# Will this change to a Trainium2 kernel pass its check?

The kernel runs 3 model parts in a row (sdxl, openelm, qwen317) on the 8 cores of one Trainium2 chip. It is written with Tile and Bass and kept as a source tree under src/, which a build step joins into one file. The check builds it, runs it in the instruction-level simulator with the race detector on, and compares the outputs with a reference. The source before the change passes.

## The change

~~~diff
--- a/src/common/stream.py
+++ b/src/common/stream.py
@@ -3,6 +3,11 @@
     return w.rearrange("(k p) n -> p k n", p=p)
 def runs(w, groups, tiles):
     return w.rearrange("(g p j) n -> p g j n", g=groups, j=tiles)
+def in_columns(tensor, part, source, n=2):
+    width = source.shape[-1] // n
+    return [(tensor, part[..., width * i:width * i + width], source[..., width * i:width * i + width]) for i in range(n)]
+def by_row(tensor, part, source):
+    return [(tensor, part[:, :, j], source[:, :, j]) for j in range(source.shape[2])]
 class Stream:
     def __init__(self, k, loads):
         self.k, self.loads, self.i = k, loads, 0
--- a/src/openelm/loads.py
+++ b/src/openelm/loads.py
@@ -1,13 +1,13 @@
-from src.common.stream import runs, tiles
+from src.common.stream import by_row, in_columns, runs, tiles
 def loads(k):
     t, ins = k.t, k.ins
     by_run = lambda w: w.rearrange("p (g j) n -> p g j n", j=3)
-    out = {"e_qkv": [(t["e_wq"], by_run(t["e_wq"][:]), runs(ins["openelm_w_q"], 4, 3))]}
+    out = {"e_qkv": by_row(t["e_wq"], by_run(t["e_wq"][:]), runs(ins["openelm_w_q"], 4, 3))}
     out["e_qkv"] += [(t["e_wkv"], by_run(t["e_wkv"][:, a]), runs(ins["openelm_w_" + n], 4, 3)) for a, n in enumerate("kv")]
     wo = tiles(ins["openelm_w_o"])
-    out["e_wo"] = [(t["e_wo"], t["e_wo"][:, 3 * i:3 * i + 3, :], wo[:, 3 * i:3 * i + 3, :]) for i in range(2)]
+    out["e_wo"] = in_columns(t["e_wo"], t["e_wo"][:], wo)
     out["e_up"] = [(t["e_w" + n[0]], by_run(t["e_w" + n[0]][:]), runs(ins["openelm_w_" + n], 4, 3)) for n in ("gate", "up")]
     w = ins["openelm_w_down"]
-    out["e_down"] = [(t["e_wdn"], t["e_wdn"][:, 0:3, :], tiles(w[0:384, :])), (t["e_wdn"], t["e_wdn"][0:64, 3, :], w[384:448, :])]
+    out["e_down"] = in_columns(t["e_wdn"], t["e_wdn"][:, 0:3, :], tiles(w[0:384, :])) + [(t["e_wdn"], t["e_wdn"][0:64, 3, :], w[384:448, :])]
     return out
 
--- a/src/qwen317/loads.py
+++ b/src/qwen317/loads.py
@@ -1,13 +1,13 @@
-from src.common.stream import runs
+from src.common.stream import by_row, in_columns, runs
 def loads(k):
     t, ins = k.t, k.ins
     out = {}
-    for i in range(4):
+    for i in range(2):
         for n in ("gate", "up"):
-            w, dst = runs(ins["qwen317_w_" + n], 4, 4), t["q_w" + n[0]]
-            out.setdefault(f"q_{n}{i // 2}", []).append((dst, dst[:, 4 * i:4 * i + 4, :], w[:, i]))
+            w, dst = runs(ins["qwen317_w_" + n], 4, 4), t["q_w" + n[0]][:].rearrange("p (g j) n -> p g j n", j=4)
+            out[f"q_{n}{i}"] = by_row(t["q_w" + n[0]], dst[:, 2 * i:2 * i + 2], w[:, 2 * i:2 * i + 2])
     w = ins["qwen317_w_down"].rearrange("(a p b) n -> a p b n", a=2, b=3)
     for a in range(2):
-        out[f"q_down{a}"] = [(t["q_wdn"], t["q_wdn"][:, 3 * a:3 * a + 3, :], w[a])]
+        out[f"q_down{a}"] = in_columns(t["q_wdn"], t["q_wdn"][:, 3 * a:3 * a + 3, :], w[a])
     return out
 
--- a/src/sdxl/loads.py
+++ b/src/sdxl/loads.py
@@ -1,5 +1,5 @@
 import concourse.bass as bass
-from src.common.stream import runs, tiles
+from src.common.stream import in_columns, runs, tiles
 from src.sdxl.config import KT_MEM
 from src.sdxl.cross_kv import RUN
 def loads(k):
@@ -13,14 +13,14 @@
     out["ckv"] += [(t["s_wckv"], t["s_wckv"][:, i].rearrange("p (g j) n -> p g j n", j=RUN), runs(ins[n], KT_MEM // RUN, RUN))
                    for i, n in enumerate(("sdxl_w_ck", "sdxl_w_cv"))]
     wo, dst = ins["sdxl_w_o"], t["s_wo"]
-    out["wo"] = [(dst, dst[:, 0:2, :], tiles(wo[0:256, :])), (dst, dst[0:64, 2, :], wo[256:320, :])]
+    out["wo"] = in_columns(dst, dst[:, 0:2, :], tiles(wo[0:256, :])) + [(dst, dst[0:64, 2, :], wo[256:320, :])]
     for n in ("cq", "co"):
         w, dst = tiles(ins["sdxl_w_" + n]), t["s_w" + n]
         for i in range(2):
-            out[f"w{n}{i}"] = [(dst, dst[:, 5 * i:5 * i + 5, :], w[:, 5 * i:5 * i + 5, :])]
+            out[f"w{n}{i}"] = in_columns(dst, dst[:, 5 * i:5 * i + 5, :], w[:, 5 * i:5 * i + 5, :])
     for n in ("gate", "up"):
         dst, w = t["s_w" + n[0]], tiles(ins["sdxl_w_" + n])
         out[n] = [(dst, dst[:, 5 * i:5 * i + 5, :], w[:, 5 * i:5 * i + 5, :]) for i in range(2)]
-    out["down"] = [(t["s_wdn"], t["s_wdn"][:], tiles(ins["sdxl_w_down"]))]
+    out["down"] = in_columns(t["s_wdn"], t["s_wdn"][:], tiles(ins["sdxl_w_down"]))
     return out
 
~~~

## Review

The diff adds in_columns and by_row to src/common/stream.py, just above the class Stream, and recuts a number of the load lists into other slices, most of these lists into more triples. The read begins at that hunk: how does Stream turn a list of triples into DMA instructions, on which queue, and does anything there count or order the triples?

~~~text
$ cat -n src/common/stream.py | sed -n '1,60p'
1	RING = 6
2	def tiles(w, p=128):
3	    return w.rearrange("(k p) n -> p k n", p=p)
4	def runs(w, groups, tiles):
5	    return w.rearrange("(g p j) n -> p g j n", g=groups, j=tiles)
6	class Stream:
7	    def __init__(self, k, loads):
8	        self.k, self.loads, self.i = k, loads, 0
9	        self.sems = [k.tc.alloc_semaphore(f"stream{i}") for i in range(RING)]
10	    def issue(self, done, steps):
11	        sp, counts = self.k.sp, [0] * RING
12	        for step in steps:
13	            for tensor, part, source in self.loads[step]:
14	                r = self.i % RING
15	                if counts[r]:
16	                    sp.wait_ge(self.sems[r], counts[r])
17	                sp.dma_start(out=part, in_=source).then_inc(self.sems[r], 16)
18	                counts[r] += 16
19	                done.setdefault((self.sems[r], counts[r]), []).append(tensor[:])
20	                self.i += 1
21	        return self.sems[r], counts[r]
22	    def go(self, *steps, sent=()):
23	        k, done = self.k, {}
24	        with k.tc.tile_critical(name="stream_" + steps[0], done=done):
25	            for name in sent:
26	                k.sp.clobber_nop([k.sp.lower_ap(k.t[name][:])])
27	            last = self.issue(done, steps)
28	            done[last].extend(k.t[name][:] for name in sent)
~~~

Lines 10 to 21 show that each triple takes one of six semaphores in turn, that a second triple on a semaphore first waits for the earlier count, and that counts restart at zero in each issue while self.i carries on. Stream.go passes done to tile_critical. Which lines of src/ call go, and with which steps and sent names, so that the triples per critical can be counted?

~~~text
$ grep -rnE '\.go\(|Stream\(|loads\(|tile_critical|stream\.(sems|issue|i)\b|RING' src
src/sdxl/attn.py:98:            source.go((0, 0, 0, 3, 3, 3, 2, 3, 2, 0)[u])
src/sdxl/loads.py:5:def loads(k):
src/qwen317/loads.py:2:def loads(k):
src/schedule.py:14:    return Stream(k, s_loads.loads(k) | e_loads.loads(k) | q_loads.loads(k))
src/schedule.py:18:        stream.go("x", "qkv")
src/schedule.py:19:        stream.go("ckv", "wo", "wcq0", "wcq1", "wco0")
src/schedule.py:28:        stream.go("wco1", "gate", "up", sent=["opS0", "opS1a", "opS1b", "ckvS"])
src/schedule.py:31:        setup.burst(k, "small_tables", k.pool, tables.small_loads(k))
src/schedule.py:32:        stream.go("down", "e_qkv", "e_wo", sent=["h3S"])
src/schedule.py:36:        stream.go("e_up", "q_gate0", sent=["rsS0", "rsS1", "rsS2", "rsS3a", "rsS3b"])
src/schedule.py:39:        stream.go("q_gate1", "e_down", sent=["e_kvS"])
src/schedule.py:42:        stream.go("q_up0", "q_up1", "q_down0", sent=["e_hS"])
src/schedule.py:49:        stream.go("q_down1", sent=["q_hS"])
src/common/stream.py:1:RING = 6
src/common/stream.py:9:        self.sems = [k.tc.alloc_semaphore(f"stream{i}") for i in range(RING)]
src/common/stream.py:11:        sp, counts = self.k.sp, [0] * RING
src/common/stream.py:14:                r = self.i % RING
src/common/stream.py:24:        with k.tc.tile_critical(name="stream_" + steps[0], done=done):
src/common/order.py:53:    with k.tc.tile_critical(name=name, done=done):
src/common/setup.py:14:    with k.tc.tile_critical(name=name, done={(sem, 16 * len(loads)): [t[:] for t in tensors.values()]}):
src/common/setup.py:19:    burst(k, "small_first", k.act, consts.small_loads(k, 0))
src/common/setup.py:21:    burst(k, "small", k.pool, own_rows(k) + consts.small_loads(k, 1))
src/common/consts.py:70:def small_loads(k, group):
src/openelm/tables.py:5:def small_loads(k):
src/openelm/loads.py:2:def loads(k):
~~~

The last result put the eight calls of stream.go in src/schedule.py, lines 18 to 49, with their steps and sent names. What stands between these calls, which computations follow each critical, and how do the sent tiles tie the stream on sp to the exchanges?

~~~text
$ cat -n src/schedule.py | sed -n '1,60p'
1	from src.common import consts, setup
2	from src.common.order import section
3	from src.common.stream import Stream
4	from src.openelm import attn as e_attn, ffn as e_ffn, hand_over, loads as e_loads, plan as e_plan, qkv as e_qkv, tables
5	from src.qwen317 import ffn as q_ffn, intake as q_intake, loads as q_loads, plan as q_plan
6	from src.sdxl import attn, ffn, loads as s_loads, plan as s_plan, qkv, rows
7	STEPS = ["setup", "s_self", "s_ckv", "s_mix", "s_oproj", "s_cq", "s_rows", "s_ag", "s_ffn", "s_rs", "e_in", "e_kv", "e_attn", "e_ag", "e_ffn", "e_rs",
8	         "q_in", "q_ag", "q_ffn", "q_rs", "q_sum", "end"]
9	def plan(k):
10	    for table in (consts.REGIONS, s_plan.REGIONS, e_plan.REGIONS, q_plan.REGIONS):
11	        k.t.place_all(table)
12	    for table in (s_plan.BANKS, e_plan.BANKS, q_plan.BANKS):
13	        k.t.plan_banks(table)
14	    return Stream(k, s_loads.loads(k) | e_loads.loads(k) | q_loads.loads(k))
15	def run(k):
16	    stream = plan(k)
17	    with k.tc.manual_schedule():
18	        stream.go("x", "qkv")
19	        stream.go("ckv", "wo", "wcq0", "wcq1", "wco0")
20	        setup.load_first(k)
21	        with section(k, "constants") as s:
22	            consts.make(s)
23	        qkv.run(k)
24	        qkv.exchange(k)
25	        setup.load(k)
26	        attn.run(k)
27	        attn.exchange(k)
28	        stream.go("wco1", "gate", "up", sent=["opS0", "opS1a", "opS1b", "ckvS"])
29	        rows.run(k)
30	        ffn.gather(k)
31	        setup.burst(k, "small_tables", k.pool, tables.small_loads(k))
32	        stream.go("down", "e_qkv", "e_wo", sent=["h3S"])
33	        ffn.run(k)
34	        ffn.exchange(k)
35	        hand_over.finish(k)
36	        stream.go("e_up", "q_gate0", sent=["rsS0", "rsS1", "rsS2", "rsS3a", "rsS3b"])
37	        with e_qkv.exchange(k):
38	            hand_over.run(k)
39	        stream.go("q_gate1", "e_down", sent=["e_kvS"])
40	        e_attn.run(k)
41	        e_ffn.gather(k)
42	        stream.go("q_up0", "q_up1", "q_down0", sent=["e_hS"])
43	        with e_ffn.exchange(k):
44	            e_ffn.run(k)
45	        q_intake.run(k)
46	        q_ffn.gather(k)
47	        q_intake.own_out(k)
48	        q_intake.send_out(k)
49	        stream.go("q_down1", sent=["q_hS"])
50	        hand_over.store_out(k)
51	        q_intake.store_out(k)
52	        q_ffn.run(k)
53	        q_ffn.exchange(k)
54	        q_ffn.finish(k)
~~~

The place of the stream calls in src/schedule.py is known from the grep of go. The diff changes the slices written into several weight tiles, so their declared shapes decide coverage: where in src/ are those tiles declared, and with what shapes, pools and dtypes?

~~~text
$ grep -rnE 'e_wq|e_wkv|e_wo|e_wdn|q_wg|q_wu|q_wdn|s_wo|s_wcq|s_wco|s_wdn|s_wckv|q_w"|s_w"' src
src/sdxl/cross_kv.py:19:            inst = s.pe.eng.matmul(self.ps.rearrange("p (a n) -> p a n", a=2), t["memT"][:, kk, :], t["s_wckv"][:, :, kk, :], start=kk == 0, stop=kk == KT_MEM - 1)
src/sdxl/cross.py:29:                inst = s.pe.eng.matmul(ps[:, b, :], t["s_wcq"][:, kk, col:col + 128], t["h2T"][:, kk, :], start=kk == 0, stop=kk == KT - 1)
src/sdxl/cross.py:78:    s.ready(pe, pe.n, t["s_wcq"])
src/sdxl/attn.py:80:                inst = s.pe.eng.matmul(ps[:, 0:width], t["mixS"][0:rows, i, 128 * m:128 * m + 128], t["s_wo"][0:rows, i, a:a + width], start=i == 0, stop=i == 2)
src/sdxl/attn.py:118:        s.finished(s.pe, "qT", "kTo", "kTr", "qT2", "kTo2", "kTr2", "vo", "vr", "P", "PT", "ident", "mixS", "s_wo", "memT", "s_wckv")
src/sdxl/rows.py:49:            n = project(s, sums, lambda i: t["cmT"][:, i, :], lambda i: t["s_wco"][:, i, :], range(a, b), first=False, last=b == KT)
src/sdxl/rows.py:54:        s.finished(s.pe, "opR", "sumF", "xr", "rows6", "lanes2", "resid", "identf", "ident", "pair2", "h2T", "s_wco", "ckR", "cqT", "ckT",
src/sdxl/plan.py:18:    ("s_wckv", 19200, [128, 2, 16, 160], BF16, "setup", "s_self"),
src/sdxl/plan.py:19:    ("s_wo", 29440, [128, 3, 1280], BF16, "setup", "s_self"),
src/sdxl/plan.py:22:    ("s_wcq", 60160, [128, 10, 1280], BF16, "setup", "s_cq"),
src/sdxl/plan.py:23:    ("s_wco", 85760, [128, 10, 1280], BF16, "setup", "s_rows"),
src/sdxl/plan.py:26:    ("s_wdn", 111360, [128, 5, 1280], BF16, "s_mix", "s_ffn"),
src/sdxl/ffn.py:46:        partial_sums(s, banks, lambda i, m: t["hid"][:, i, 128 * m:128 * m + 128], lambda i: t["s_wdn"][:, i, :], range(HIDDEN), ready,
src/sdxl/ffn.py:48:        s.finished(s.pe, "ident", "h3Ra", "h3Rb", "s_wg", "s_wu", "s_wdn", "hid")
src/sdxl/loads.py:11:    out["qkv"] = [(t["s_w" + n], t["s_w" + n][:].rearrange("p (g j) n -> p g j n", j=2), runs(ins["sdxl_w_" + n], 5, 2)) for n in "kvq"]
src/sdxl/loads.py:13:    out["ckv"] += [(t["s_wckv"], t["s_wckv"][:, i].rearrange("p (g j) n -> p g j n", j=RUN), runs(ins[n], KT_MEM // RUN, RUN))
src/sdxl/loads.py:15:    wo, dst = ins["sdxl_w_o"], t["s_wo"]
src/sdxl/loads.py:18:        w, dst = tiles(ins["sdxl_w_" + n]), t["s_w" + n]
src/sdxl/loads.py:22:        dst, w = t["s_w" + n[0]], tiles(ins["sdxl_w_" + n])
src/sdxl/loads.py:24:    out["down"] = [(t["s_wdn"], t["s_wdn"][:], tiles(ins["sdxl_w_down"]))]
src/qwen317/plan.py:8:    ("q_wg", 0, [128, 16, 768], BF16, "s_rs", "q_ffn"),
src/qwen317/plan.py:9:    ("q_wu", 24576, [128, 16, 768], BF16, "e_ag", "q_ffn"),
src/qwen317/plan.py:10:    ("q_wdn", 105472, [128, 6, 2048], BF16, "e_ag", "q_ffn"),
src/qwen317/ffn.py:29:            for ps, w in zip(banks[2 * a:2 * a + 2], ("q_wg", "q_wu")):
src/qwen317/ffn.py:48:    part = lambda n, steps, **ends: accumulate(s, banks[n], lambda i: t["q_hid"][:, i, :], lambda i: t["q_wdn"][:, i, 512 * n:512 * n + 512],
src/qwen317/ffn.py:64:        s.early(s.pe, reads=("q_wg", "q_wu"), writes=(k.pair[0], k.pair[1]))
src/qwen317/ffn.py:70:        s.finished(s.pe, t["q_hT"], t["q_wg"], t["q_wu"], t["q_hn"], t["q_hid"], t["q_wdn"], t["ident"])
src/qwen317/loads.py:7:            w, dst = runs(ins["qwen317_w_" + n], 4, 4), t["q_w" + n[0]]
src/qwen317/loads.py:11:        out[f"q_down{a}"] = [(t["q_wdn"], t["q_wdn"][:, 3 * a:3 * a + 3, :], w[a])]
src/schedule.py:32:        stream.go("down", "e_qkv", "e_wo", sent=["h3S"])
src/openelm/attn.py:49:            inst = pe.eng.matmul(p[32 * q:32 * q + 32, :], t["e_mT"][:, i, :], t["e_wo"][:, i, 384 * q:384 * q + 384], start=False, stop=i == 5)
src/openelm/attn.py:60:        s.finished(s.pe, *(t[x] for x in ("e_qT", "kvR", "ident", "identf", "pair4", "e_mask", "e_v", "e_P", "e_PT", "e_mT", "e_wo", "resid", "e_xn", "ste")), *k.pair)
src/openelm/hand_over.py:19:        s.early(s.pe, reads=("e_wq", "e_wkv"))
src/openelm/hand_over.py:24:        s.finished(s.pe, *(t[x] for x in ("ident", "pair4", "y0", "e_hT", "e_wq", "e_wkv", "e_rot", "e_xn", "ste")), *k.pair)
src/openelm/plan.py:11:    ("e_wq", 25600, [128, 12, 768], BF16, "s_ag", "e_in"),
src/openelm/plan.py:12:    ("e_wkv", 44032, [128, 2, 12, 192], BF16, "s_ag", "e_in"),
src/openelm/plan.py:13:    ("e_wo", 53248, [128, 6, 1536], BF16, "s_ag", "e_attn"),
src/openelm/plan.py:16:    ("e_wdn", 93184, [128, 4, 1536], BF16, "e_kv", "e_ffn"),
src/openelm/ffn.py:43:        partial_sums(s, banks, lambda a, m: t["e_hid"][0:ROWS[a], a, 128 * m:128 * m + 128], lambda a: t["e_wdn"][0:ROWS[a], a, :],
src/openelm/ffn.py:45:        s.finished(s.pe, "ident", "e_hRa", "e_hRb", "e_wg", "e_wu", "e_wdn", "e_hid")
(45 lines in all)
~~~

src/schedule.py lines 18 to 49 gave the order of the criticals and the declarations show e_wq as [128, 12, 768] and q_wg as [128, 16, 768]. How reader waits follow from a done table with several keys is open. Which lines of lib/concourse define tile_critical and handle done?

~~~text
$ grep -rnE 'tile_critical|\bdone\b|Ellipsis|sem_clear|clear_sem' lib/concourse
(library or docs, not printed)
~~~

That search pointed to lib/concourse/tile_rust.pyi line 849, where tile_critical takes done as a dict from a semaphore and count to access patterns. Following Stream.go line 24, the read asks: what does the docstring say of several counts on one semaphore, of resets between criticals, and of waits inside the body?

~~~text
$ cat -n lib/concourse/tile_rust.pyi | sed -n '845,915p'
(library or docs, not printed)
~~~

The stub at that place holds the signature alone and does not show what happens with several counts on one semaphore or with resets. The rules may stand in prose, so the question for docs/ is: which lines describe tile_critical, its done table, and the clearing of its semaphores?

~~~text
$ grep -rnE 'tile_critical|done=|\bdone\[|`done`' docs
(library or docs, not printed)
~~~

The search pointed to lines 118 to 160 of 02-tile.md. On done=, line 147 there says that a tile listed under more than one key counts as finished only when every one of those values has been reached, and that listed values are relative to the entry of the section. The next read asks: what do those lines require of body waits, of sections that share a semaphore, and of several DMAs in flight?

~~~text
$ cat -n docs/trainium-docs/programming-models/02-tile.md | sed -n '118,176p'
(library or docs, not printed)
~~~

Lines 147 and 157 of that page settle the count for done=: listed values are relative to the section's entry, a tile listed under more than one key needs all of them, and the body's own increment of a listed semaphore waits for the total of the section before it (line 174 excepts increments from other cores). in_columns indexes with an ellipsis. Does lib/concourse show access patterns accepting an ellipsis or any limit on it?

~~~text
$ grep -rnE '[Ee]llipsis|EllipsisType|\[\.\.\.,|def __getitem__' lib/concourse
(library or docs, not printed)
~~~

Lines 605, 617 and 691 of lib/concourse/kernels/tile_matmul.py, each in one arm of a conditional, index ap with an ellipsis and a key, so that form exists; whether it holds for the slices of in_columns was not shown. Readers run in sections of src/common/order.py, found with the tile_critical grep: how do ready, early and finished there make an engine wait for a whole weight tile, and could a partial load pass them?

~~~text
$ cat -n src/common/order.py | sed -n '1,75p'
1	from contextlib import contextmanager
2	from concourse import mybir
3	class Lane:
4	    def __init__(self, name, eng, sem):
5	        self.name, self.eng, self.sem = name, eng, sem
6	        self.start()
7	    def start(self):
8	        self.n, self.seen = 0, {}
9	    def did(self, inst):
10	        inst.then_inc(self.sem, 1)
11	        self.n += 1
12	        return self.n
13	    def wait(self, lane, n=None):
14	        n = lane.n if n is None else n
15	        if self.seen.get(lane.name, 0) < n:
16	            self.eng.wait_ge(lane.sem, n)
17	            self.seen[lane.name] = n
18	    def copy(self, out, src, scale=None):
19	        if self.name == "act":
20	            return self.did(self.eng.copy(out, src) if scale is None else self.eng.activation(out, src, mybir.ActivationFunctionType.Copy, scale=scale))
21	        if scale is None:
22	            return self.did(self.eng.tensor_copy(out, src))
23	        return self.did(self.eng.tensor_scalar(out=out, in0=src, scalar1=scale, scalar2=None, op0=mybir.AluOpType.mult))
24	    def take(self, pe, n, out, src, scale=None):
25	        self.wait(pe, n)
26	        return self.copy(out, src, scale)
27	class Section:
28	    def __init__(self, k, done):
29	        self.k, self.done, self.last, self.sealed = k, done, [], []
30	        self.pe, self.act, self.dve, self.pool = (k.lanes[n] for n in ("pe", "act", "dve", "pool"))
31	        for lane in k.lanes.values():
32	            lane.start()
33	    def ready(self, lane, n, *tensors):
34	        self.done.setdefault((lane.sem, n), []).extend(t[:] for t in tensors)
35	    def finished(self, lane, *tensors):
36	        self.last.append((lane, [self.k.t[t] if isinstance(t, str) else t for t in tensors]))
37	    def early(self, lane, reads=(), writes=()):
38	        for nop, tensors in ((lane.eng.keepalive_nop, reads), (lane.eng.clobber_nop, writes)):
39	            if tensors:
40	                nop([lane.eng.lower_ap((self.k.t[t] if isinstance(t, str) else t)[:]) for t in tensors])
41	    def seal(self, *lanes):
42	        self.sealed += lanes
43	    def close(self):
44	        for lane in self.sealed:
45	            mark = self.k.t["seal_" + lane.name]
46	            lane.did(lane.eng.copy(mark[:], self.k.t["epsc"][0:1, 0:1]) if lane.name == "act" else lane.eng.memset(mark[:], 0.0))
47	            self.finished(lane, mark)
48	        for lane, tensors in self.last:
49	            self.ready(lane, lane.n, *tensors)
50	@contextmanager
51	def section(k, name):
52	    done = {}
53	    with k.tc.tile_critical(name=name, done=done):
54	        s = Section(k, done)
55	        yield s
56	        s.close()
~~~

Lines 33 to 40 and 50 to 56 show that sections list whole tiles with done, and early names whole tiles. Stream.issue now blocks sp more often: which lines of src/ put other instructions on sp, or wait on it?

~~~text
$ grep -rnE '\bsp\b|nc\.sync|clobber_nop|alloc_semaphore|handshake' src
src/qwen317/intake.py:41:            k.sp.dma_start(out=out[q, h], in_=t["y1R"][rows])
src/qwen317/ffn.py:99:    for i, queue in enumerate((k.sp, k.act)):
src/common/stream.py:9:        self.sems = [k.tc.alloc_semaphore(f"stream{i}") for i in range(RING)]
src/common/stream.py:11:        sp, counts = self.k.sp, [0] * RING
src/common/stream.py:16:                    sp.wait_ge(self.sems[r], counts[r])
src/common/stream.py:17:                sp.dma_start(out=part, in_=source).then_inc(self.sems[r], 16)
src/common/stream.py:26:                k.sp.clobber_nop([k.sp.lower_ap(k.t[name][:])])
src/common/order.py:38:        for nop, tensors in ((lane.eng.keepalive_nop, reads), (lane.eng.clobber_nop, writes)):
src/common/setup.py:12:    sem = k.tc.alloc_semaphore(name)
src/common/kernel.py:10:        self.pe, self.act, self.dve, self.pool, self.sp = tc.nc.tensor, tc.nc.scalar, tc.nc.vector, tc.nc.gpsimd, tc.nc.sync
src/common/kernel.py:13:        self.lanes = {n: Lane(n, e, tc.alloc_semaphore("lane_" + n)) for n, e in
src/common/kernel.py:15:        self.pid, self.on_pool = tc.nc.sync.partition_id(), None
src/openelm/hand_over.py:34:            k.sp.dma_start(out=out[c, h], in_=t["y0R"][rows])
~~~

Besides Stream, the grep shows stores at src/qwen317/intake.py line 41 and src/openelm/hand_over.py line 34, plus a queue loop at src/qwen317/ffn.py line 99. Bytes inside one section remain: src/openelm/plan.py places e_wq at 25600, e_wkv at 44032 and e_wo at 53248, but where do e_wg and e_wu lie relative to q_wg at 0 with 24576 bytes?

~~~text
$ cat -n src/openelm/plan.py | sed -n '1,45p'
1	from src.common.arena import F32, BF16
2	BANKS = {
3	    "e_intake": [("picked", (0,), ()), ("small", (1,), ()), ("turned", (2,), ()), ("spare", (7,), ())],
4	    "e_qkv": [("products", (4, 5), ()), ("kv_turned", (3,), ()), ("q_turned", (6,), ())],
5	    "e_attn": [("scores", (0, 1, 2), ()), ("turned", (3, 4, 5), ()), ("values", (6,), ()), ("spare", (7,), ()), ("mixed", (6,), ("values",)),
6	               ("sums", (0,), ("scores",)), ("small", (1,), ("scores",)), ("rows_turned", (2,), ("scores",))],
7	    "e_ffn": [("spare", (7,), ()), ("ring", tuple(range(8)), ("spare",))],
8	    "e_sum": [("sums", (0,), ()), ("spare", (4,), ())],
9	}
10	REGIONS = [
11	    ("e_wq", 25600, [128, 12, 768], BF16, "s_ag", "e_in"),
12	    ("e_wkv", 44032, [128, 2, 12, 192], BF16, "s_ag", "e_in"),
13	    ("e_wo", 53248, [128, 6, 1536], BF16, "s_ag", "e_attn"),
14	    ("e_wg", 71680, [128, 12, 448], BF16, "s_rs", "e_ffn"),
15	    ("e_wu", 82432, [128, 12, 448], BF16, "s_rs", "e_ffn"),
16	    ("e_wdn", 93184, [128, 4, 1536], BF16, "e_kv", "e_ffn"),
17	    ("e_tab", 207360, [96, 4, 5, 32], F32, "s_ffn", "e_in"),
18	    ("e_mask", 209920, [128, 256], BF16, "s_ffn", "e_attn"),
19	    ("e_cs", 210688, [96, 2, 32], BF16, "s_ag", "s_ffn"),
20	    ("e_g", 210816, [96, 2, 64], BF16, "s_ag", "s_ffn"),
21	    ("e_iq", 211072, [128, 1], F32, "s_ag", "s_ffn"),
22	    ("e_ik", 206080, [128, 256], BF16, "s_ffn", "s_ffn"),
23	    ("kvR", 139776, [128, 8, 3, 32], BF16, "e_kv", "e_attn"),
24	    ("e_hRa", 150528, [128, 8, 192], BF16, "e_ag", "e_ffn"),
25	    ("e_hRb", 153600, [128, 8, 192], BF16, "e_ag", "e_ffn"),
26	    ("e_rsRa", 156672, [128, 1536], BF16, "e_rs", "q_in"),
27	    ("e_rsRb", 159744, [128, 1536], BF16, "e_rs", "q_in"),
28	    ("y1R", 61440, [128, 8, 384], BF16, "e_ffn", "end"),
29	    ("ste", 132352, [128, 32], F32, "e_in", "q_in"),
30	    ("e_xn", 177152, [128, 384], BF16, "e_in", "e_attn"),
31	    ("e_hT", 178176, [128, 12, 32], BF16, "e_in", "e_in"),
32	    ("e_q5", 179200, [96, 5, 64], F32, "e_in", "e_in"),
33	    ("e_tmp", 180480, [96, 4, 5, 32], F32, "e_in", "e_in"),
34	    ("e_rot", 183040, [96, 6, 64], BF16, "e_in", "e_in"),
35	    ("e_kvS", 183808, [128, 96], BF16, "e_in", "e_kv"),
36	    ("e_qT", 184064, [64, 3, 128], BF16, "e_in", "e_attn"),
37	    ("e_v", 184832, [128, 3, 2, 64], BF16, "e_attn", "e_attn"),
38	    ("e_P", 185600, [128, 3, 256], BF16, "e_attn", "e_attn"),
39	    ("e_sq", 187392, [96, 5, 64], F32, "e_in", "e_in"),
40	    ("e_PT", 187392, [128, 3, 2, 128], BF16, "e_attn", "e_attn"),
41	    ("e_mT", 188928, [128, 6, 32], BF16, "e_attn", "e_attn"),
42	    ("e_hS", 189440, [128, 12, 32], BF16, "e_attn", "e_ag"),
43	    ("e_hid", 190208, [128, 4, 256], BF16, "e_ffn", "e_ffn"),
44	    ("e_sil", 192512, [128, 2, 256], BF16, "e_ffn", "e_ffn"),
45	    ("e_rsS0", 194560, [128, 1536], BF16, "e_ffn", "e_rs"),
~~~

The plan puts e_wg at 71680 and e_wu at 82432, away from q_wg, which ends at 24576, so e_up and q_gate0 share no bytes. Coverage, ring counts, reader waits and sp order come out sound on the lines read; the build's acceptance of the new slices stays open. Does the changed kernel pass the check?

## Verdict

1. The change recuts weight loads by column halves or by run row j. The order of steps, sent tiles and placements stay.
2. Coverage: in_columns gives two disjoint halves of the last dimension, 640 of 1280, 768 of 1536, 1024 of 2048; by_row gives each j of the same rearranged view on both sides. q_gate0 and q_gate1 keep groups 0-1 and 2-3. The e_wdn and s_wo remainder rows remain loaded.
3. Ring: more triples share six semaphores. src/common/stream.py lines 15-18 wait for the earlier count before reuse, so a count belongs to one DMA. By 02-tile.md line 157, with done= Tile keeps track of a listed semaphore's value up to the close of the context, raises a constant wait_ge in the body by what the semaphore held when the section began, and makes an increment wait for the full count of the section before it (line 174 excepts increments from other cores), which covers self.i carrying on.
4. Readers: line 19 lists the whole tile under each piece's key; 02-tile.md line 147 requires all keys. Sections in src/common/order.py list whole tiles too, so no piece is missed.
5. Deadlock weighs most: sp now blocks more often. The added waits are for DMAs already issued on sp; the stores at intake.py line 41 and hand_over.py line 34 are merely delayed. No new cycle appears.
6. Memory: e_wg starts at 71680, q_wg ends at 24576; no placement changes.
7. Open: build acceptance of ellipsis slices. tile_matmul.py lines 605, 617 and 691 use that form, so acceptance is likely.

Forecast: passes.

## The check

~~~text
tile_stack_sdxl_openelm_qwen317.py: 41 modules, 1706 lines
Relative error of output 0 in the simulator: 4.892e-03
Relative error of output 1 in the simulator: 6.229e-03
Relative error of output 2 in the simulator: 7.329e-03
1 passed
~~~

## What the pass rests on

The changed kernel passed, with relative errors from 4.892e-03 to 7.329e-03 on the three outputs. The recut lists put more triples on six semaphores, and the wait at lines 15 and 16 of the listing of src/common/stream.py keeps one DMA per semaphore in flight inside a section. How does the check respond when that wait is taken away and nothing else is altered?

The wait in Stream.issue, lines 15 and 16 of that listing, guards the meaning of each listed count: value 16 on a ring semaphore belongs to the first DMA of the section on it, because the second DMA starts after that value is reached. Without the wait, two DMAs on one semaphore can be in flight together within a section such as the one for down, e_qkv and e_wo, which holds nine triples. A wait for the first count can then be met by increments of either DMA, so the race detector should likely report a semaphore race.

~~~diff
--- a/src/common/stream.py
+++ b/src/common/stream.py
@@ -17,8 +17,6 @@
         for step in steps:
             for tensor, part, source in self.loads[step]:
                 r = self.i % RING
-                if counts[r]:
-                    sp.wait_ge(self.sems[r], counts[r])
                 sp.dma_start(out=part, in_=source).then_inc(self.sems[r], 16)
                 counts[r] += 16
                 done.setdefault((self.sems[r], counts[r]), []).append(tensor[:])
~~~

The build accepts the kernel, and the simulator's race detector stops the run with SemaphoreRace on one of the stream semaphores, likely in the first section that holds more than six triples.

~~~text
tile_stack_sdxl_openelm_qwen317.py: 41 modules, 1704 lines
E   concourse.bass_interp.WorkerRaceCondition: Worker process crashed during simulation: 1 (exit code 1), 2 (exit code 1), 3 (exit code 1), 4 (exit code 1), 5 (exit code 1), 6 (exit code 1), 7 (exit code 1), 8 (exit code 1)
E   Worker 1 raised bass_rust.SemaphoreRace: SP (I-257) increments semaphore 110:stream5 from 16 to 32 and is not ordered after PE (I-469)'s wait for it >= 16, which can be met by SP (I-251) (incremented it to 16) and also by this update: on hardware the wait may pass after either.
E   (The other workers' errors are in this exception's `raised`, and on stderr.)
1 failed
~~~

## Why

The change recuts weight load lists, most of them into more triples, and Stream.issue in src/common/stream.py deals the triples over six semaphores. When a section returns to a semaphore, the wait at lines 15 and 16 of the listing holds sp until the earlier count is reached, before the next DMA on it is issued. The changed kernel passed with that wait. With it removed, worker 1 raised SemaphoreRace on stream5: PE's wait for 16 could be met by SP's increment to 16 and also by its increment to 32. That run bears out the wait; the runs do not isolate the slice coverage or the whole-tile listing. In these runs, waiting on sp for the earlier count before reusing a stream semaphore within a section held, and reusing it without that wait failed with a semaphore race.

Read before the verdict: src/common/stream.py:1-60, src/schedule.py:1-60, lib/concourse/tile_rust.pyi:845-915, docs/trainium-docs/programming-models/02-tile.md:118-176, src/common/order.py:1-75, src/openelm/plan.py:1-45.
